# Will this change to a Trainium2 kernel pass its check?

The kernel runs 3 model parts in a row (ast, owsm, falcon3) on the 8 cores of one Trainium2 chip. It is written with Tile and Bass and kept as a source tree under src/, which a build step joins into one file. The check builds it, runs it in the instruction-level simulator with the race detector on, and compares the outputs with a reference. The source before the change passes.

## The change

~~~diff
--- a/src/schedule.py
+++ b/src/schedule.py
@@ -33,7 +33,7 @@
         return self.home, 1, [self.rows[:, :]]
     def store(self, out):
         s = self.s
-        s.nc.sync.dma_start(out=out[:, :], in_=self.rows[:, :], max_dma_last_dim=2048, cond=s.core(s.sp) == 0)
+        s.nc.sync.dma_start(out=out[:, :], in_=self.rows[:, :], max_dma_last_dim=512, cond=s.core(s.sp) == 0)
 def ast(s):
     x, loaded = s.a["y_bf"], setup.begin(s)
     halves = [(loaded, ast_norm.stats(s, x)(b, loaded)) for b in range(2)]
@@ -67,15 +67,17 @@
         s.exchange = Exchange(s, handle, names)
         pieces = ast_plan.pieces(ins) + owsm_plan.pieces(ins) + falcon_plan.pieces(ins)
         s.stream = Stream(tc, s.sp, s.pe, a.touch, pieces)
-        with section(s, "layers", [y0.done(), y1.done()]):
+        with section(s, "layers", [y0.done()]):
             halves, made, clean = ast(s)
             mark = owsm_layer.branches(s, *owsm_layer.attention(s, halves, clean, y0), made)
-            hid = hidden.run(s, falcon_norm.gain(s, falcon_norm.send(s, mark)))
+            got = falcon_norm.send(s, mark)
+        y0.store(outs[0])
+        with section(s, "falcon", [y1.done()]):
+            hid = hidden.run(s, falcon_norm.gain(s, got))
             y1.send(hid)
             res = down.residual(s, y1.rows, y1.got)
             y1.arrive()
             got = down.run(s, hid)
-        y0.store(outs[0])
         y1.store(outs[1])
         with section(s, "finish"):
             s.sp.wait(down.finish(s, got, res))
~~~

## Review

The change splits the section named layers in two, moves y0.store between them and narrows max_dma_last_dim from 2048 to 512. This look is to find out how section is used and how done, store and the class of y0 and y1 are written in src/schedule.py.

~~~text
$ cat -n src/schedule.py | sed -n '1,80p'
1	from src.ast import config as ast_config
2	from src.ast import layer as ast_layer
3	from src.ast import norm as ast_norm
4	from src.ast import plan as ast_plan
5	from src.common import setup
6	from src.common.arena import BF, T
7	from src.common.exchange import CORES, Exchange
8	from src.common.section import section
9	from src.common.state import State
10	from src.common.stream import Stream
11	from src.falcon3 import config as falcon_config
12	from src.falcon3 import down, hidden
13	from src.falcon3 import norm as falcon_norm
14	from src.falcon3 import plan as falcon_plan
15	from src.owsm import config as owsm_config
16	from src.owsm import edges
17	from src.owsm import layer as owsm_layer
18	from src.owsm import norm as owsm_norm
19	from src.owsm import plan as owsm_plan
20	from src.owsm import positions
21	from src.owsm import taps
22	class Result:
23	    def __init__(self, s, name, width):
24	        self.s, self.name, self.width = s, name, width
25	        self.rows, self.home = s.nc.dram_tensor(name, [640, width], BF, addr_space="Shared"), s.tc.alloc_semaphore(name + "_home")
26	    def send(self, after):
27	        self.got, gone = self.s.exchange.gather(self.name, self.rows[:, :], self.s.a["y_bf"][0:T, 0:self.width], "R t d -> S (R t) d", after)
28	        self.s.free.give("y_bf", gone)
29	    def arrive(self):
30	        self.s.pool.wait(self.got)
31	        self.s.nc.gpsimd.drain().then_inc(self.home, 1)
32	    def done(self):
33	        return self.home, 1, [self.rows[:, :]]
34	    def store(self, out):
35	        s = self.s
36	        s.nc.sync.dma_start(out=out[:, :], in_=self.rows[:, :], max_dma_last_dim=2048, cond=s.core(s.sp) == 0)
37	def ast(s):
38	    x, loaded = s.a["y_bf"], setup.begin(s)
39	    halves = [(loaded, ast_norm.stats(s, x)(b, loaded)) for b in range(2)]
40	    clean, made, hankel = [], [], []
41	    def columns():
42	        for i, c in enumerate(s.cols[1:]):
43	            c.turn(s.ident, ast_config.TURN_BANKS[i])
44	        clean.append(edges.clear(s))
45	    def first():
46	        setup.rest(s)
47	        hankel.append(positions.load(s))
48	    def diagonals(l):
49	        made.append(taps.build(s, l, ast_config.LAYERS))
50	    def bias():
51	        s.toeplitz = positions.flip(s, hankel[0])
52	    def nothing():
53	        pass
54	    for l in range(ast_config.LAYERS):
55	        others = [bias if l else first, nothing if l else columns, lambda: diagonals(l)]
56	        each = owsm_norm.stats(s) if l == ast_config.LAYERS - 1 else ast_norm.stats(s, s.a["x"])
57	        halves = ast_layer.run(s, l, x, halves, others, each)
58	        x = s.a["x"]
59	    return halves, made[-1], clean[0]
60	def run(tc, ins, outs):
61	    s = State(tc, ins, outs)
62	    nc, a = s.nc, s.a
63	    y0, y1 = Result(s, "y0", 768), Result(s, "y1", 1024)
64	    names = ast_config.EXCHANGES + owsm_config.EXCHANGES + falcon_config.EXCHANGES
65	    shared = [a[n][:] for n in ("hall", "recv", "edges", "fall", "fgot", "fout")] + [y0.rows[:, :], y1.rows[:, :]]
66	    with nc.allow_low_precision("bf16 matmul operands"), tc.collective(replica_groups=CORES, shared_outs=shared, sems=2 * len(names)) as handle:
67	        s.exchange = Exchange(s, handle, names)
68	        pieces = ast_plan.pieces(ins) + owsm_plan.pieces(ins) + falcon_plan.pieces(ins)
69	        s.stream = Stream(tc, s.sp, s.pe, a.touch, pieces)
70	        with section(s, "layers", [y0.done(), y1.done()]):
71	            halves, made, clean = ast(s)
72	            mark = owsm_layer.branches(s, *owsm_layer.attention(s, halves, clean, y0), made)
73	            hid = hidden.run(s, falcon_norm.gain(s, falcon_norm.send(s, mark)))
74	            y1.send(hid)
75	            res = down.residual(s, y1.rows, y1.got)
76	            y1.arrive()
77	            got = down.run(s, hid)
78	        y0.store(outs[0])
79	        y1.store(outs[1])
80	        with section(s, "finish"):
~~~

src/schedule.py showed y0 and y1 as DRAM results whose home semaphore is incremented in arrive; the section receives done(). This look is to find out what section does with that list at its start and end.

~~~text
$ cat -n src/common/section.py | sed -n '1,60p'
1	from contextlib import contextmanager
2	@contextmanager
3	def section(s, name, others=()):
4	    end, done, s.a.touched = s.tc.alloc_semaphore("end_" + name.replace(" ", "_")), {}, {}
5	    with s.tc.tile_critical(name=name.replace(" ", "_"), done=done):
6	        yield
7	        lines = (s.pe, s.act, s.dve, s.pool)
8	        for line in lines:
9	            line.eng.drain().then_inc(end, 1)
10	        for sem, value, tensors in others:
11	            done[(sem, value)] = list(tensors)
12	        done[(end, len(lines))] = [t[:] for t in (*s.a.touched.values(), s.a.psum)]
~~~

The lines of src/schedule.py show arrive called on y1 at line 76, and no call of it on y0 was in that file. This look is to find out where src/ calls section, arrive and tile_critical.

~~~text
$ grep -rnE 'section\(|\.arrive\(|tile_critical|\.done\(|\.store\(' src
src/schedule.py:70:        with section(s, "layers", [y0.done(), y1.done()]):
src/schedule.py:76:            y1.arrive()
src/schedule.py:78:        y0.store(outs[0])
src/schedule.py:79:        y1.store(outs[1])
src/schedule.py:80:        with section(s, "finish"):
src/common/section.py:3:def section(s, name, others=()):
src/common/section.py:5:    with s.tc.tile_critical(name=name.replace(" ", "_"), done=done):
src/owsm/output.py:11:    s.stream.done("oo1", marks[-1])
src/owsm/layer.py:21:    y0.arrive()
src/owsm/mlp.py:33:    s.stream.done("mup3", marks[-1])
src/owsm/project.py:76:            s.stream.done("oqkv", used)
src/owsm/unit.py:23:    s.stream.done("in3", marks[-1])
src/owsm/merge.py:36:                s.stream.done(f"{weights}{k // 4}", s.pe.step(mm))
src/owsm/merge.py:40:    s.stream.done(f"{weights}{order[-1] // 4}", product.mark)
src/owsm/local.py:23:    s.stream.done("out1", marks[-1])
src/ast/output.py:14:    s.stream.done(f"a{l}oB", product.mark)
src/ast/feed.py:20:    s.stream.done(f"a{l}up5", marks[-1])
src/ast/feed.py:36:                s.stream.done(f"a{l}down{k // 4}", s.pe.step(mm))
src/ast/feed.py:40:    s.stream.done(f"a{l}down5", product.mark)
src/ast/project.py:82:            s.stream.done(f"a{self.l}qkv", used)
src/falcon3/hidden.py:23:            s.stream.done(f"up{k // 4}", mark)
~~~

section.py drains PE, ACT, DVE and POOL and fills done after the body, with no line for SP; y0.arrive is in src/owsm/layer.py line 21. src/common/section.py resets s.a.touched at each start, so the arena decides which tiles each section names. This look is to find out how touch and touched work in the arena.

~~~text
$ cat -n src/common/arena.py | sed -n '1,80p'
1	from concourse import mybir
2	BF, F32 = mybir.dt.bfloat16, mybir.dt.float32
3	BASE, END = 16512, 229344
4	P, T, C = 128, 80, 8
5	def size(shape, dtype):
6	    n = 1
7	    for d in shape[1:]:
8	        n *= d
9	    return -(-n * (2 if dtype == BF else 4) // 32) * 32
10	def plan(entries, at):
11	    out = {}
12	    for name, shape, dtype in entries:
13	        out[name] = (at, shape, dtype)
14	        at += size(shape, dtype)
15	    return out, at
16	FIXED, AT = plan([
17	    ("ident", [P, P], BF), ("flip", [P, P], BF), ("cols", [P, 384], F32), ("cols16", [P, 32], BF), ("rows", [P, 1024], BF), ("qrows", [P, 640], BF),
18	    ("stats", [P, 64], F32), ("small", [P, 64], F32), ("roots", [P, 16], BF), ("rootb", [P, 2, 320], BF), ("biases", [P, 16], F32), ("x", [P, 1024], F32), ("y_bf", [P, 1024], BF),
19	    ("xhat", [P, 1024], BF), ("xmine", [P, 8 * T], BF), ("hmine", [P, 8, T], BF), ("yt", [P, 8, T], BF), ("hall", [P, C, 6 * T], BF), ("send", [P, 672], BF),
20	    ("recv", [P, C * 84], BF), ("vrow", [P, 192], BF), ("hidt", [P, 24, T], BF), ("spare", [P, 640], BF),
21	], BASE)
22	ATTEND, ATTEND_END = plan([
23	    ("hallk", [P, 6, C * T], BF), ("qt", [P, 2, 640], BF), ("kt", [P, 2, 640], BF), ("v", [P, 5, 192], BF), ("prob", [P, 3, 640], BF), ("probt", [P, 2, 5, P], BF),
24	], AT)
25	OWSM, OWSM_END = plan([
26	    ("hloc", [P, 8, T], BF), ("aext", [P, 8, 82], BF), ("uext", [P, 8, 86], BF), ("edge", [P, 2, 40], BF), ("edges", [P, 10, 2, 40], BF),
27	    ("valid", [P, 96], BF), ("pick", [P, 2, 96], BF), ("gated", [P, 8, 82], BF), ("pair", [P, 16, 82], BF), ("merged", [P, 16, T], BF),
28	    ("taps", [P, 40, P], BF), ("mtaps", [P, 48, P], BF),
29	], ATTEND_END)
30	OVER = [
31	    plan([("raw", [P, 2, P], F32)], FIXED["hidt"][0]), plan([("u32", [P, 1024], F32)], FIXED["hidt"][0]), plan([("biased", [P, 2, 640], F32)], FIXED["hidt"][0]),
32	    plan([("mixn", [P, 672], BF)], FIXED["send"][0]), plan([("toeplitz", [P, 2, 1152], BF)], OWSM["pair"][0]), plan([("hankel", [P, 2, 1152], BF)], OWSM["mtaps"][0] + 7680),
33	    plan([("stage", [P, 3, P], BF)], OWSM["gated"][0]),
34	    plan([("fall", [P, C, 8 * T], BF), ("fh", [P, 16, 96], BF), ("fsilu", [P, 2, 384], F32), ("fhid", [P, 8, 96], BF)], ATTEND["hallk"][0]),
35	    plan([("fpart", [P, 2048], BF), ("fgot", [P, C, 256], BF), ("fres", [P, 256], BF), ("ffin", [P, 256], BF), ("fout", [P, C, 256], BF)], OWSM["taps"][0]),
36	]
37	RING = OWSM_END
38	PLAN = FIXED | ATTEND | OWSM
39	for over, _ in OVER:
40	    PLAN = PLAN | over
41	assert FIXED["hidt"][0] + size([P, 1280], F32) <= AT and OVER[-2][1] <= ATTEND_END and OVER[-1][1] <= OWSM_END
42	class Arena:
43	    def __init__(self, tc):
44	        self.nc = tc.nc
45	        self.slab = self.nc.alloc_sbuf_tensor("arena", [P, (END - self.nc.sbuf_base) // 2 - 64], BF)
46	        self.psum = self.nc.alloc_psum_tensor("banks", [P, 8, 512], F32)
47	        self.t = {name: self.nc.alloc_sbuf_tensor_at(name, shape, dtype, offset=at) for name, (at, shape, dtype) in PLAN.items()}
48	        self.touched = {}
49	    def __getitem__(self, name):
50	        return self.touch(self.t[name])
51	    def touch(self, tensor):
52	        return self.touched.setdefault(tensor.name, tensor)
53	    def bank(self, b, width, n=1):
54	        return self.psum[:, b:b + n, 0:width] if n > 1 else self.psum[:, b, 0:width]
55	    def bank_bf(self, b, width):
56	        return self.psum[:, b, 0:width // 2].bitcast(BF)
~~~

The section code leaves SP out of its drains, and src/schedule.py line 69 hands s.sp to Stream. This look is to find out what Stream issues and waits for on SP.

~~~text
$ cat -n src/common/stream.py | sed -n '1,80p'
1	from src.common import arena
2	from src.common.order import Loads
3	LANES, SHORT = 3, 2048
4	class Piece:
5	    def __init__(self, name, shape, parts, late=False):
6	        self.name, self.shape, self.parts, self.late = name, shape, parts, late
7	        self.bytes = arena.size(shape, arena.BF)
8	def by_rows(name, src):
9	    k = src.shape[0] // 128
10	    return Piece(name, [128, k, src.shape[1]], [((slice(None), j), src[128 * j:128 * j + 128, :]) for j in range(k)])
11	class Stream:
12	    def __init__(self, tc, sp, pe, touch, pieces):
13	        self.nc, self.sp, self.pe, self.touch, self.pieces = tc.nc, sp, pe, touch, pieces
14	        self.lanes = [Loads(tc, f"lane{i}") for i in range(LANES)]
15	        self.index = {p.name: i for i, p in enumerate(pieces)}
16	        self.next, self.limit, self.gates, self.marks, self.used, self.tile, self.landed = 0, 0, {}, {}, [], {}, {}
17	        at, live = arena.RING, []
18	        for i, p in enumerate(pieces):
19	            if at + p.bytes > arena.END:
20	                at = arena.RING
21	            p.at, at = at, at + p.bytes
22	            p.need = max((j + 1 for j, q in live if q.at < p.at + p.bytes and p.at < q.at + q.bytes), default=0)
23	            live = [(j, q) for j, q in live if j >= p.need] + [(i, p)]
24	    def allow(self, last, *marks):
25	        self.gates[self.limit] = marks
26	        self.limit = self.index[last] + 1
27	        self.run()
28	    def run(self):
29	        while self.next < self.limit and self.pieces[self.next].need <= len(self.used):
30	            p, lane = self.pieces[self.next], self.lanes[self.next % LANES]
31	            self.sp.wait(lane.all(), *self.gates.pop(self.next, ()), *self.used[p.need - 1:p.need] if p.need else ())
32	            t = self.tile[p.name] = self.touch(self.nc.alloc_sbuf_tensor_at("w_" + p.name, p.shape, arena.BF, offset=p.at))
33	            for where, src in p.parts:
34	                lane.start(self.nc.sync.dma_start(out=t[where], in_=src, max_dma_last_dim=SHORT))
35	            self.landed[p.name] = lane.all()
36	            self.next += 1
37	    def get(self, name, *lines):
38	        for line in lines or (self.pe,):
39	            line.wait(self.landed[name])
40	        return self.touch(self.tile[name])
41	    def done(self, name, mark):
42	        last = self.index[name]
43	        for i in range(len(self.used), last + 1):
44	            if i == last or not self.pieces[i].late:
45	                self.marks.setdefault(i, mark)
46	        while len(self.used) in self.marks:
47	            self.used.append(max([self.marks[len(self.used)], *self.used[-1:]], key=lambda m: m[1]))
48	        self.run()
~~~

Hazards named: lost order between the layers and falcon sections; tensors captured outside touch; a POOL or SP wait that blocks; an early y0.store; width 768 against 512. src/common/stream.py lines 31 to 34 put waits and DMA starts on SP. y0 and y1 pass through s.exchange.gather; this look is to find out which engine sends, which waits, and which semaphores the exchange uses.

~~~text
$ cat -n src/common/exchange.py | sed -n '1,80p'
1	from src.common.order import Arrival
2	CORES = [list(range(8))]
3	class Exchange:
4	    def __init__(self, s, handle, names):
5	        self.s, self.cc = s, handle
6	        self.got = {n: Arrival(handle.sems[2 * i]) for i, n in enumerate(names)}
7	        self.sent = {n: Arrival(handle.sems[2 * i + 1]) for i, n in enumerate(names)}
8	    def _send(self, name, out, in_, after, how):
9	        nc, got, sent = self.s.nc, self.got[name], self.sent[name]
10	        self.s.pool.wait(*after)
11	        inc = self.cc.remote_dma_broadcast_einops(out, in_, remote_sem=got.handle, local_sem=sent.handle, **how)
12	        return got.add(inc), sent.add(nc.gpsimd.remote_dma_broadcast_local_sem_inc)
13	    def gather(self, name, out, in_, pattern, after):
14	        return self._send(name, out, in_, after, {"repeat": pattern})
15	    def scatter(self, name, out, in_, pattern, after):
16	        return self._send(name, out, in_, after, {"rearrange": pattern})
17	    def left(self, name):
18	        return self.sent[name], self.sent[name].n
19	    def settle(self):
20	        self.s.pool.wait(*[(e, e.n) for e in (*self.sent.values(), *self.got.values()) if e.n])
~~~

The exchange shows POOL waiting and sending, with handle semaphores that no done list names. The changed section boundary falls between falcon_norm.send and falcon_norm.gain. This look is to find out which engines and tensors these two functions use and what the value got carries across the boundary.

~~~text
$ cat -n src/falcon3/norm.py | sed -n '1,60p'
1	from concourse import mybir
2	from src.common import norm
3	from src.common.arena import C, T
4	from src.falcon3.config import FIRST, KT, N, TURN_BANKS, XT
5	ALU, ACT = mybir.AluOpType, mybir.ActivationFunctionType
6	SUM = 56
7	def send(s, after):
8	    nc, a, y = s.nc, s.a, s.a["y_bf"][0:T]
9	    s.act.wait(*after)
10	    s.act.wait(s.act.step(nc.scalar.activation(a["u32"][0:T], y, ACT.Square, accum_out=norm.col(s, SUM))))
11	    s.act.wait(s.act.step(nc.scalar.activation(norm.col(s, SUM + 1), norm.col(s, SUM), ACT.Ln, bias=norm.col(s, norm.EPS6), scale=1.0 / 1024)))
12	    root = s.act.step(nc.scalar.activation(norm.col(s, SUM + 1), norm.col(s, SUM + 1), ACT.Exp, scale=-0.5))
13	    s.table("silu")
14	    s.dve.wait(root, *after)
15	    s.free.take(s.dve, of=["xhat"])
16	    marks = [s.dve.step(nc.vector.tensor_scalar(a["xhat"][0:T, 512 * i:512 * i + 512], y[:, 512 * i:512 * i + 512], norm.col(s, SUM + 1), None, ALU.mult)) for i in range(2)]
17	    s.free.take(s.dve, of=["xmine"])
18	    (ps, mark), = norm.turn(s, TURN_BANKS[:1], XT, marks)
19	    s.dve.wait(mark)
20	    copied = s.dve.step(nc.vector.tensor_copy(a["xmine"][:].rearrange("p (t k) -> p t k", k=XT), ps.rearrange("p k t -> p t k")))
21	    s.free.give(TURN_BANKS[0], copied)
22	    got, sent = s.exchange.gather("gather_f", a["fall"][:], a["xmine"][:], "R p f -> S p R f", [copied])
23	    s.free.give("xmine", sent)
24	    return got
25	def gain(s, got):
26	    nc, a = s.nc, s.a
27	    tokens = a["fall"][:].rearrange("p c (t k) -> p (c t) k", k=XT)[:, FIRST:FIRST + N, :]
28	    assert FIRST + N == C * T
29	    marks = []
30	    for k in range(KT):
31	        line, out, src, g = (s.act if k % 3 == 2 else s.dve), a["fh"][:, k, :], tokens[:, :, k % XT], s.cols[2].col("fg", k)
32	        line.wait(got)
33	        if line is s.act:
34	            marks.append(line.step(nc.scalar.activation(out, src, ACT.Copy, scale=g)))
35	        else:
36	            marks.append(line.step(nc.vector.tensor_scalar(out, src, g, None, ALU.mult)))
37	    return marks
~~~

gain reads s.cols[2] and waits on got, and gather_f writes fall. The new section holds hidden.run. This look is to find out which tensors, banks and waits hidden.run uses, and whether it reaches them through the touching accessor.

~~~text
$ cat -n src/falcon3/hidden.py | sed -n '1,70p'
1	from concourse import mybir
2	from src.common import warm
3	from src.falcon3.config import GATE_BANKS, HID, KT, LAST, N, UP_BANKS, WARM_BANK, WARM_GATHER
4	ALU, ACT = mybir.AluOpType, mybir.ActivationFunctionType
5	def run(s, gained):
6	    nc, a, ready = s.nc, s.a, []
7	    warm.keep(s, WARM_BANK, WARM_GATHER[0])
8	    s.stream.allow(LAST, s.pe.last())
9	    warm.keep(s, WARM_BANK, WARM_GATHER[1])
10	    s.free.take(s.pe, of=GATE_BANKS + UP_BANKS)
11	    for k in range(KT):
12	        s.pe.wait(gained[k])
13	        for i in range(2):
14	            for b, name in ((GATE_BANKS[i], "gate"), (UP_BANKS[i], "up")):
15	                w = s.stream.get(f"{name}{k // 4}")
16	                for m in range(4):
17	                    f = 512 * i + 128 * m
18	                    mm = nc.tensor.matmul(a.bank(b, 4 * N)[:, N * m:N * m + N], w[:, k % 4, f:f + 128], a["fh"][:, k, :], start=k + m == 0, stop=k == KT - 1, skip_group_check=True)
19	            mark = s.pe.step(mm)
20	            if k == KT - 1:
21	                ready.append(mark)
22	        if k % 4 == 3:
23	            s.stream.done(f"up{k // 4}", mark)
24	    marks = []
25	    for i in range(2):
26	        s.act.wait(ready[i])
27	        s.dve.wait(ready[i], s.act.step(nc.scalar.activation(a["fsilu"][:, i], a.bank(GATE_BANKS[i], 4 * N), ACT.Silu)))
28	        done = s.dve.step(nc.vector.tensor_tensor(a["fhid"][:, 4 * i:4 * i + 4, :].rearrange("p m t -> p (m t)"), a["fsilu"][:, i], a.bank(UP_BANKS[i], 4 * N), ALU.mult))
29	        s.free.give(GATE_BANKS[i], done)
30	        s.free.give(UP_BANKS[i], done)
31	        marks += [done] * (HID // 2)
32	    return marks
~~~

The new section also holds down.residual and down.run, and the finish section holds down.finish. This look is to find out which engines, queues and tensors they use and which marks cross from falcon to finish.

~~~text
$ cat -n src/falcon3/down.py | sed -n '1,80p'
1	import concourse.bass as bass
2	from concourse import mybir
3	from src.common.order import Loads
4	from src.falcon3.config import DOWN_BANKS, FIRST, HID, N, SUM_BANK
5	ALU = mybir.AluOpType
6	def run(s, hid):
7	    nc, a = s.nc, s.a
8	    s.free.take(s.pe, of=DOWN_BANKS)
9	    def product(c, k):
10	        w = s.stream.get(f"fdown{k // 2}")
11	        return nc.tensor.matmul(a.bank(DOWN_BANKS[c], 512)[0:N], a["fhid"][:, k, :], w[:, k % 2, 512 * c:512 * c + 512], start=k == 0, stop=k == HID - 1)
12	    s.pe.wait(*hid[0:4])
13	    for k in range(4):
14	        for c in range(4):
15	            product(c, k)
16	    s.pe.wait(*hid[4:8])
17	    sent = []
18	    for c in range(4):
19	        for k in range(4, HID):
20	            mm = product(c, k)
21	        line, copy = ((s.dve, nc.vector.tensor_copy), (s.act, nc.scalar.copy))[c % 2]
22	        line.wait(s.pe.step(mm))
23	        sent.append(line.step(copy(a["fpart"][0:N, 512 * c:512 * c + 512], a.bank(DOWN_BANKS[c], 512)[0:N])))
24	    return s.exchange.scatter("scatter_f", a["fgot"][0:N], a["fpart"][0:N], "R t (S c) -> S t R c", sent)[0]
25	def residual(s, y1, got):
26	    loads = Loads(s.tc, "fres")
27	    s.sp.wait(got)
28	    loads.start(s.nc.sync.dma_start(out=s.a["fres"][0:N], in_=y1[FIRST:FIRST + N, bass.ds((s.core(s.sp) % 4) * 256, 256)]))
29	    return loads.all()
30	def finish(s, got, res):
31	    nc, a, ps = s.nc, s.a, s.a.bank(SUM_BANK, 256)[0:N]
32	    one = a["ident"][0:N, 0:N]
33	    s.free.take(s.pe, of=[SUM_BANK])
34	    s.pe.wait(res)
35	    nc.tensor.matmul(ps, one, a["fres"][0:N], start=True, stop=False)
36	    s.pe.wait(got)
37	    for r in range(8):
38	        mm = nc.tensor.matmul(ps, one, a["fgot"][0:N, r, :], start=False, stop=r == 7)
39	    s.dve.wait(s.pe.step(mm))
40	    done = s.dve.step(nc.vector.tensor_copy(a["ffin"][0:N], ps))
41	    return s.exchange.gather("result", a["fout"][0:N], a["ffin"][0:N], "R t c -> S t R c", [done])[0]
~~~

Loads and Arrival come from src/common/order.py, and marks pass across the new boundary. This look is to find out how a line steps and waits and whether any counter is tied to one section.

~~~text
$ cat -n src/common/order.py | sed -n '1,80p'
1	class Line:
2	    def __init__(self, tc, eng, name):
3	        self.eng, self.sem, self.n, self.seen = eng, tc.alloc_semaphore(name), 0, {}
4	    def step(self, inst):
5	        inst.then_inc(self.sem, 1)
6	        self.n += 1
7	        return self, self.n
8	    def last(self):
9	        return self, self.n
10	    def wait(self, *marks):
11	        for by, n in marks:
12	            if n > self.seen.get(by, 0):
13	                self.eng.wait_ge(by.sem, n)
14	                self.seen[by] = n
15	class Loads:
16	    def __init__(self, tc, name):
17	        self.sem, self.n = tc.alloc_semaphore(name), 0
18	    def start(self, dma):
19	        dma.then_inc(self.sem, 16)
20	        self.n += 16
21	    def all(self):
22	        return self, self.n
23	class Arrival:
24	    def __init__(self, handle):
25	        self.handle, self.sem, self.n = handle, handle.sem, 0
26	    def add(self, n):
27	        self.n += n
28	        return self, self.n
29	class Credits:
30	    def __init__(self):
31	        self.users = {}
32	    def take(self, *lines, of):
33	        for name in of:
34	            marks = self.users.pop(name, ())
35	            for line in lines:
36	                line.wait(*marks)
37	    def give(self, name, *marks):
38	        self.users[name] = [*self.users.get(name, ()), *marks]
~~~

hidden.py and down.py reach tensors through s.a and stream.get; hidden.run calls warm.keep. This look is to find out which tensors warm.keep uses and how it reaches them.

~~~text
$ cat -n src/common/warm.py | sed -n '1,30p'
1	def keep(s, bank, n):
2	    s.free.take(s.pe, of=[bank])
3	    s.pe.wait(s.qrows.ready())
4	    rows = s.a["qrows"]
5	    for _ in range(n):
6	        mm = s.nc.tensor.matmul(s.a.bank(bank, 512), rows[:, 0:128], rows[:, 0:512], start=True, stop=True)
7	    s.pe.step(mm)
~~~

keep goes through s.a, so falcon touches qrows again. y0.arrive is at src/owsm/layer.py line 21. This look is to find out where y0.send stands and what POOL waits for before the home increment.

~~~text
$ cat -n src/owsm/layer.py | sed -n '1,50p'
1	from src.owsm import attend, edges, local, merge, mlp, norm, output, project, unit
2	from src.owsm.config import LOADS
3	def attention(s, halves, clean, y0):
4	    after = [mark for mark, _ in halves]
5	    got, hloc = norm.run(s, halves)
6	    x_ready = norm.residual(s, after)
7	    folded, biases = project.prepare(s)
8	    cleared = project.clear(s)
9	    unit_marks, gate = unit.project(s, hloc)
10	    s.stream.allow(LOADS[0], unit_marks[0])
11	    centred = unit.centre(s, unit_marks)
12	    ready = project.keys_and_queries(s, got, folded, biases, cleared)
13	    relayed = project.relay(s, got)
14	    own = unit.turn(s, centred)
15	    edges_got = edges.gather(s, [*own, gate], clean)
16	    y0.send(after)
17	    s.dve.wait(clean, s.toeplitz)
18	    extended = []
19	    arrived = attend.run(s, ready, relayed, {6: lambda: extended.append(edges.extend(s, edges_got))})
20	    s.stream.allow(LOADS[1], s.exchange.left("scatter_o"))
21	    y0.arrive()
22	    return arrived, extended[0], x_ready
23	def branches(s, arrived, extended, x_ready, taps):
24	    loc = local.run(s, extended, taps)
25	    att = output.run(s, arrived)
26	    return mlp.run(s, merge.run(s, att, loc, x_ready))
~~~

y0.arrive ends attention, after y0.send. The unit of max_dma_last_dim stays open.

## Verdict

1. The change closes section layers after falcon_norm.send, opens falcon, moves y0.store between them and cuts store pieces to 512.
2. Tensors: section.py line 4 resets touched, but hidden, down and keep reach tensors through s.a, and stream.get touches its tile again (stream.py line 40). Conflicts with the tiles that layers touched wait for end_layers at 4 (section.py lines 8 to 12).
3. Transfers in flight: end_layers covers no SP load or gather_f. Readers keep their own waits: landed (stream.py line 39), got (norm.py line 32). Ring reuse keeps used marks and lane.all (stream.py line 31).
4. Counts: Line, Loads and Arrival semaphores are in no done list, so their counts run on. y0_home gets its increment from y0.arrive in layers (layer.py line 21), y1_home from y1.arrive in falcon; each list matches.
5. Blocking, the weightiest risk: y0.store holds SP until y0_home. POOL gives that after y0.got, whose send precedes it (layer.py line 16), and needs no falcon load.
6. y0.store reads rows behind y0_home, as before.
7. Open: the cut's unit, which no line printed so far gives. Likely harmless.

Forecast: passes.

## The check

~~~text
tile_stack_ast_owsm_falcon3.py: 44 modules, 1500 lines
Relative error of output 0 in the simulator: 4.431e-03
Relative error of output 1 in the simulator: 5.516e-03
Relative error of output 2 in the simulator: 6.318e-03
1 passed
~~~

## What the pass rests on

The check passed with errors of 4.431e-03, 5.516e-03 and 6.318e-03, so the early y0.store was safe in that run. Without the wait in Result.arrive, does anything else order the y0 arrivals before the store?

The earlier y0.store rests on y0_home meaning that all rows have arrived. POOL waits for y0.got in Result.arrive (src/schedule.py line 30) before its drain increments y0_home, and Tile lets y0.store start on that value. Without the wait the increment says nothing about the remote writes of other cores, and y0.store on SP has no wait of its own on y0.got. y1.store stays ordered, because down.residual waits for y1.got on SP. Core 0 should then read y0 with no order against the arrivals, likely a data race.

~~~diff
--- a/src/schedule.py
+++ b/src/schedule.py
@@ -27,7 +27,6 @@
         self.got, gone = self.s.exchange.gather(self.name, self.rows[:, :], self.s.a["y_bf"][0:T, 0:self.width], "R t d -> S (R t) d", after)
         self.s.free.give("y_bf", gone)
     def arrive(self):
-        self.s.pool.wait(self.got)
         self.s.nc.gpsimd.drain().then_inc(self.home, 1)
     def done(self):
         return self.home, 1, [self.rows[:, :]]
~~~

Data race: the race detector likely raises RaceCondition on core 0, worker 1, for the y0 DRAM tensor, between the read by y0.store on SP and a remote write of the y0 gather.

~~~text
tile_stack_ast_owsm_falcon3.py: 44 modules, 1499 lines
E   concourse.bass_interp.WorkerRaceCondition: Worker process crashed during simulation: 1 (exit code 1)
E   Worker 1 raised bass_rust.RaceCondition: Multi-core race on y0: prior op issued by core 2, current op issued by core 0 (detected on core 0)
E   READ(y0) without proper synchronization with prior op WRITE(y0) that updates collective_12_88 to 4, but this READ only waited on collective_12_88 >= 0. The current op is SDMA packets on HWDGE queue of SP (qSPDynamicHW) engines 0,1,2,3,4,5,6,7,8,9,10,11,12,13,14,15 (#183 on engine 0).
E   Prior Instruction I-2671 :  PL RemoteDMABroadcastHostgenTriggerAnt out=[dt.bfloat16@y0_set:[[1, 1], [1, 491520]]] in=[dt.bfloat16@timed_kernel/y_bf_106_set:[[1024, 80], [1, 768]]] contiguous_bytes=1536 remote_sem=120 remote_sem_name=collective_12_88 local_sem_update=SyncUpdate(sync_type='semaphore', id=121, ant_name='collective_13_88', update_mode='sem-add-imm', update_value=16, update_reg=None) src_stride_d=0 src_stride_i=262144 src_stride_j=0 dst_stride_s=122880 dst_stride_i=1536 dst_stride_j=0 dim_i=80 dim_j=1 dst_shared=True cce=0 cce_dtype=0 replica_group_size=8 port_peer_only=False  layer=timed_kernel
E   Current Instruction I-3925 :  SP DMACopy wait:S[DMAHOSTGEN0_88]>=16 out=[dt.bfloat16@out_0_set:R[SP_tmp_4627][[256, 1920], [1, 256]], R64[SP_bcreg1_lo:SP_bcreg1_hi]] in=[dt.bfloat16@y0_set:[[256, 1920], [1, 256]], R64[SP_bcreg1_lo:SP_bcreg1_hi]] queue=qSPDynamicHW mode=Copy oob_is_err=False cce_op=AluOpType.bypass single_packet=False ant_dge_precooked=False  update:S[DMAHW0_88]+=16 layer=timed_kernel
E   Prior WRITE AP: PhysicalAccessPattern(ap=[[768, 80], [1, 768]], offset=122880, dtype=dt.bfloat16, dynamic_ap_info=None, memref='y0', memsetref='y0_set', shape_register=None, bass_ap=None)
E   Current READ AP: PhysicalAccessPattern(ap=[[256, 1920], [1, 256]], offset=0, dtype=dt.bfloat16, dynamic_ap_info=None, memref='y0', memsetref='y0_set', shape_register=None, bass_ap=None)
E   Shadow view of prior WRITE:1525
E   Shadow view of current READ:2001
E   Prior Instruction Traceback:
E     File "test_sim_stack_ast_owsm_falcon3.py", line 1161, in test_tile_stack_ast_owsm_falcon3
E       _rtest()
E     File "test_sim_stack_ast_owsm_falcon3.py", line 867, in test_tile_stack_ast_owsm_falcon3
E       _ret = tile_stack_ast_owsm_falcon3_kernel(tc, ins, outs)
E     File "src/main.py:9, in tile_stack_ast_owsm_falcon3_kernel
E       schedule__run(tc, ins, outs)
E     File "src/schedule.py:71, in schedule__run
E       mark = owsm_layer__branches(s, *owsm_layer__attention(s, halves, clean, y0), made)
E     File "src/owsm/layer.py:16, in owsm_layer__attention
E       y0.send(after)
E     File "src/schedule.py:27, in send
E       self.got, gone = self.s.exchange.gather(self.name, self.rows[:, :], self.s.a["y_bf"][0:common_arena__T, 0:self.width], "R t d -> S (R t) d", after)
E     File "src/common/exchange.py:14, in gather
E       return self._send(name, out, in_, after, {"repeat": pattern})
E     File "src/common/exchange.py:11, in _send
E       inc = self.cc.remote_dma_broadcast_einops(out, in_, remote_sem=got.handle, local_sem=sent.handle, **how)
E     File "concourse/tile.py", line 989, in remote_dma_broadcast_einops
E     File "concourse/bass.py", line 830, in remote_dma_broadcast_einops
E   Current Instruction Traceback:
E     File "test_sim_stack_ast_owsm_falcon3.py", line 1161, in test_tile_stack_ast_owsm_falcon3
E       _rtest()
E     File "test_sim_stack_ast_owsm_falcon3.py", line 867, in test_tile_stack_ast_owsm_falcon3
E       _ret = tile_stack_ast_owsm_falcon3_kernel(tc, ins, outs)
E     File "src/main.py:9, in tile_stack_ast_owsm_falcon3_kernel
E       schedule__run(tc, ins, outs)
E     File "src/schedule.py:73, in schedule__run
E       y0.store(outs[0])
E     File "src/schedule.py:35, in store
E       s.nc.sync.dma_start(out=out[:, :], in_=self.rows[:, :], max_dma_last_dim=512, cond=s.core(s.sp) == 0)
E   caused by RuntimeError: in instruction I-3925: OpDebugInfo(OpDebugInfoData { op_name: None, tensorizer_id: None, filename: Some("tile_stack_ast_owsm_falcon3.py"), lineno: Some(1440), bass_funcname: Some("schedule__Result.store"), kernel_name: Some("test_tile_stack_ast_owsm_falcon3:timed_kernel"), 
1 failed
~~~

## Why

The changed kernel passed with y0.store placed between layers and falcon. In src/schedule.py, Result.arrive makes POOL wait for y0.got before its drain increments y0_home, and y0.done lists y0.rows under that semaphore for the layers section. With only the POOL wait removed, the race detector raised RaceCondition on core 0: y0.store, on SP's queue, read y0 without order against core 2's remote write. That run shows that the early store rested on this wait. The removal took the wait from y1 as well, but the message names y0. Neither run isolates the touched lists, the end_layers count or the smaller max_dma_last_dim.

In these runs, the store of y0 held where POOL waited for the arrivals before incrementing y0_home, and raced where that wait was gone.

Read before the verdict: src/schedule.py:1-80, src/common/section.py:1-60, src/common/arena.py:1-80, src/common/stream.py:1-80, src/common/exchange.py:1-80, src/falcon3/norm.py:1-60, src/falcon3/hidden.py:1-70, src/falcon3/down.py:1-80, src/common/order.py:1-80, src/common/warm.py:1-30, src/owsm/layer.py:1-50.
